# Will this change to a Trainium2 kernel pass its check?

The kernel runs 3 model parts in a row (loftr, wavlm, wan) on the 8 cores of one Trainium2 chip. It is written with Tile and Bass and kept as a source tree under src/, which a build step joins into one file. The check builds it, runs it in the instruction-level simulator with the race detector on, and compares the outputs with a reference. The source before the change passes.

## The change

~~~diff
--- a/src/common/banks.py
+++ b/src/common/banks.py
@@ -17,7 +17,7 @@
     KEYS, VALUES, QUERIES = 2, (3, 4), 5
     SCORES, TURNED, MIX = (0, 1, 2), (3, 4), (0, 1)
     VECTORS, SPARE = 7, 7
-    OUTPUT, SUM, SQUARES, SPARE_NORM = 2, 6, 7, 2
+    OUTPUT, SUM, SQUARES, SPARE_NORM = 2, 6, 7, 5
     FOLD, ROWS = 2, 3
 class Wan:
     MEM_TURNED = (0, 1, 2)
--- a/src/common/norms.py
+++ b/src/common/norms.py
@@ -1,6 +1,13 @@
 from concourse import mybir
 ALU = mybir.AluOpType
 ACT = mybir.ActivationFunctionType
+def residual(h, *, bank, done, base, xb, x, kt, n):
+    nc, dve = h.nc, h.dve
+    view = bank[:, 0 : kt * n].rearrange("p (k n) -> p k n", n=n)
+    dve.wait(h.pe, done)
+    first = dve.up(nc.vector.tensor_tensor(xb, view, base, ALU.add))
+    dve.up(nc.vector.tensor_tensor(x, view, base, ALU.add))
+    return first
 def over_tiles(ap, kt):
     return ap.unsqueeze(1).to_broadcast([ap.shape[0], kt, ap.shape[-1]])
 def center_and_scale(h, *, x, xb, ready, ones, banks, c, sq, rs, out, kt, n, eps, fill=lambda n: None, gaps=(3, 5)):
@@ -13,6 +20,7 @@
     summed = pe.up(ins)
     fill(gaps[0])
     dve.wait(pe, summed)
+    dve.wait(dve, dve.n)
     centred = dve.up(nc.vector.scalar_tensor_tensor(c, over_tiles(b0, kt), -1.0 / d, x, ALU.mult, ALU.add))
     act.wait(dve, centred)
     squared = act.up(nc.scalar.activation(sq, c, ACT.Square))
--- a/src/loftr/close.py
+++ b/src/loftr/close.py
@@ -10,13 +10,11 @@
     matmul.bias_cols(nc, h.bank[Loftr.OUTPUT][:, 0:480], t["l_bias"][0:6, 2, :], k["pick80"], 6, N)
     pe.wait(act, mixed)
     done = pe.up(matmul.weight_cols(nc, h.bank[Loftr.OUTPUT], t["l_wo"], t["l_mixT"], range(KT), 6, N))
-    dve.wait(pe, done)
-    x1 = dve.up(nc.vector.tensor_tensor(t["l_x1"][:, :, :], h.bank[Loftr.OUTPUT][:, 0:480].rearrange("p (k n) -> p k n", n=N), t["l_xT"][:, :, :], ALU.add))
-    act.wait(dve, x1)
-    return x1, act.up(nc.scalar.copy(t["l_x1b"][:, :, :], t["l_x1"][:, :, :]))
+    return norms.residual(
+        h, bank=h.bank[Loftr.OUTPUT], done=done, base=t["l_xT"][:, :, :], xb=t["l_x1b"][:, :, :], x=t["l_x1"][:, :, :], kt=KT, n=N)
 def second_norm(h, k, t, x1b, between):
     norms.center_and_scale(
-        h, x=t["l_x1"][:, :, :], xb=t["l_x1b"], ready=lambda i: i or h.pe.wait(h.act, x1b), ones=k["ones"][:, :],
+        h, x=t["l_x1"][:, :, :], xb=t["l_x1b"], ready=lambda i: i or h.pe.wait(h.dve, x1b), ones=k["ones"][:, :],
         banks=(h.bank[Loftr.SUM], h.bank[Loftr.SQUARES]), c=t["l_c"][:, :, :], sq=t["l_sq"][:, :, :], rs=t["l_rs"][:, :],
         out=t["l_n"][:, :, :], kt=KT, n=N, eps=EPS, fill=filler(h, k, h.bank[Loftr.SPARE]), gaps=(5, 0),
     )
--- a/src/loftr/layer.py
+++ b/src/loftr/layer.py
@@ -64,14 +64,14 @@
         counts = []
         banks = [h.bank[b] for b in Loftr.SOURCES]
         mixed = attend.mix(h, k, t, filler(h, k, h.bank[Loftr.SPARE_LATE]))
-        x1, x1b = close.project(h, k, t, mixed)
+        x1b = close.project(h, k, t, mixed)
         close.second_norm(h, k, t, x1b, lambda: counts.extend(crosskv.project(h, k, n, banks)))
         h.table(GELU)
         crosskv.store(h, n, banks, counts)
         h.pe.holds(*_names(t, "mix", "mixT", "x1b", "sq", "wo", "bias"), n["n_memT"], n["n_wckv"], n["n_bckv"], *h.bank[1:6])
         h.pe.holds(*(k[n] for n in ("ident", "ones", "pick80")))
-        h.dve.holds(*_names(t, "rs", "mix", "x1", "xT", "c", "sq", "n", "h"), k["vecs"], *h.bank[1:6])
-        h.act.holds(*_names(t, "mixT", "x1", "x1b", "c", "sq", "n", "h"), k["vecs"], *h.bank[1:6])
+        h.dve.holds(*_names(t, "rs", "mix", "x1", "x1b", "xT", "c", "sq", "n", "h"), k["vecs"], *h.bank[1:6])
+        h.act.holds(*_names(t, "mixT", "c", "sq", "n", "h"), k["vecs"], *h.bank[1:6])
 def feed_forward(h, k, t):
     with h.section("loftr_mlp"):
         close.feed_forward(h, k, t)
--- a/src/wan/close.py
+++ b/src/wan/close.py
@@ -11,9 +11,8 @@
         bank, turned = h.bank[Wan.FOLD[b]], h.bank[Wan.ROWS[b]]
         done = ffn.fold(h, k, parts=parts[2 * b : 2 * b + 2], bias=t["n_bias"][:, 3, :], bank=bank, first=6 * b)
         cols = slice(6 * b, 6 * b + 6)
-        (have,) = gated(h, t, banks=[bank], done=[done], gate=GATE2 + 6 * b, base=lambda _, c=cols: t["n_x3"][:, c, :], out="n_x2", at=6 * b)
-        act.wait(dve, have)
-        pe.wait(act, act.up(nc.scalar.copy(t["n_y"][:, cols, :], t["n_x2"][:, cols, :])))
+        (have,) = gated(h, t, banks=[bank], done=[done], gate=GATE2 + 6 * b, base=lambda _, c=cols: t["n_x3"][:, c, :], out="n_y", at=6 * b)
+        pe.wait(dve, have)
         view = turned[0:N, 0:384].bitcast(BF16)
         for i in range(6):
             ins = nc.tensor.transpose(view[:, i * 128 : i * 128 + 128], t["n_y"][:, 6 * b + i, :], k["ident"][:, :])
--- a/src/wan/cross.py
+++ b/src/wan/cross.py
@@ -46,11 +46,10 @@
         h, banks=[h.bank[b] for b in Wan.OUTPUT], w=quarters(t, "co"), x=t["n_cmix"], bias=t["n_bias"][:, 2, :], pick=k["pick64"],
         ready=halves(lambda c: pe.wait(*c), cmix))
     x3b = []
-    for b in range(2):
-        cols = slice(6 * b, 6 * b + 6)
-        dve.wait(pe, done[b])
-        x3 = dve.up(nc.vector.tensor_tensor(t["n_x3"][:, cols, :], tiles(h.bank[Wan.OUTPUT[b]]), t["n_x2"][:, cols, :], ALU.add))
-        act.wait(dve, x3)
-        x3b.append(act.up(nc.scalar.copy(t["n_x3b"][:, cols, :], t["n_x3"][:, cols, :])))
-    return x3b
+    for out in ("n_x3b", "n_x3"):
+        for b in range(2):
+            cols = slice(6 * b, 6 * b + 6)
+            dve.wait(pe, done[b])
+            x3b.append(dve.up(nc.vector.tensor_tensor(t[out][:, cols, :], tiles(h.bank[Wan.OUTPUT[b]]), t["n_x2"][:, cols, :], ALU.add)))
+    return x3b[0:2]
 
--- a/src/wan/layer.py
+++ b/src/wan/layer.py
@@ -93,8 +93,8 @@
         h.table(GELU)
         h.pe.holds(*_names(t, "mixB", "bias", "x2b", "sq", "q2p", "k2T", "p2", "pT2", "kv2g", "cmix", "wco0", "wco1", "wco2", "wco3", "x3b"))
         h.pe.holds(k["pick64"], k["ones"], k["ident"], *h.bank)
-        h.act.holds(*_names(t, "x2", "x2b", "sq", "rs", "p2", "neg", "tot", "pT2", "cmix", "x3", "x3b", "c", "n", "mods", "kv2g", "junk", "r2", "gg", "k2T"), *h.bank)
-        h.dve.holds(*_names(t, "mixB", "x2", "mods", "q2p", "rs", "neg", "tot", "p2", "pT2", "cmix", "x3", "c", "n", "kv2g", "gg", "r2", "k2T"), w["w_y"], k["vecs2"], *h.bank)
+        h.act.holds(*_names(t, "sq", "rs", "p2", "neg", "tot", "pT2", "cmix", "c", "n", "mods", "kv2g", "junk", "r2", "gg", "k2T"), *h.bank)
+        h.dve.holds(*_names(t, "mixB", "x2", "x2b", "x3b", "mods", "q2p", "rs", "neg", "tot", "p2", "pT2", "cmix", "x3", "c", "n", "kv2g", "gg", "r2", "k2T"), w["w_y"], k["vecs2"], *h.bank)
 def feed_forward(h, k, t):
     with h.section("wan_ffn"):
         bias = k["vecs2"][:, B_UP : B_UP + 5]
@@ -114,6 +114,6 @@
     with h.section("wan_finish"):
         close.finish(h, k, t)
         h.pe.holds(*_names(t, "parts0", "parts1", "parts2", "parts3", "bias", "y"), k["pick64"], k["ident"], *h.bank[0:4])
-        h.act.holds(*_names(t, "x2", "y"), *h.bank[0:4])
-        h.dve.holds(*_names(t, "x2", "x3", "mods"), *h.bank[0:4])
+        h.act.holds(*h.bank[0:4])
+        h.dve.holds(*_names(t, "x2", "x3", "mods", "y"), *h.bank[0:4])
 
--- a/src/wan/norm.py
+++ b/src/wan/norm.py
@@ -10,7 +10,7 @@
     )
 def second_norm(h, k, t, x3b):
     norms.center_and_scale(
-        h, x=t["n_x3"][:, :, :], xb=t["n_x3b"], ready=lambda i: i % 6 or h.pe.wait(h.act, x3b[i // 6]), ones=k["ones"][:, :],
+        h, x=t["n_x3"][:, :, :], xb=t["n_x3b"], ready=lambda i: i % 6 or h.pe.wait(h.dve, x3b[i // 6]), ones=k["ones"][:, :],
         banks=(h.bank[Wan.SUM], h.bank[Wan.SQUARES]), c=t["n_c"][:, :, :], sq=t["n_sq"][:, :, :], rs=t["n_rs"][:, :],
         out=t["n_n"][:, :, :], kt=KT, n=N, eps=EPS, fill=filler(h, k, h.bank[Wan.SPARE_NORM]), gaps=(5, 8),
     )
--- a/src/wan/output.py
+++ b/src/wan/output.py
@@ -8,20 +8,25 @@
     return bank[:, 0 : 6 * n].rearrange("p (k n) -> p k n", n=n)
 def quarters(t, name):
     return lambda k: t[f"n_w{name}{k // 3}"][:, k % 3, :]
-def gated(h, t, *, banks, done, gate, base, out, at=0):
+def gated(h, t, *, banks, done, gate, base, out, keep=False, at=0):
     nc, dve = h.nc, h.dve
     counts = []
+    cols = [slice(at + 6 * b, at + 6 * b + 6) for b in range(len(banks))]
     for b, bank in enumerate(banks):
-        cols = slice(at + 6 * b, at + 6 * b + 6)
+        g = t["n_mods"][:, gate + 6 * b : gate + 6 * b + 6].unsqueeze(2).to_broadcast([128, 6, N])
         dve.wait(h.pe, done[b])
-        dve.then(nc.vector.tensor_tensor(
-            t[out][:, cols, :], tiles(bank), t["n_mods"][:, gate + 6 * b : gate + 6 * b + 6].unsqueeze(2).to_broadcast([128, 6, N]), ALU.mult))
-        counts.append(dve.up(nc.vector.tensor_tensor(t[out][:, cols, :], t[out][:, cols, :], base(b), ALU.add)))
+        dve.then(nc.vector.tensor_tensor(t["n_x2"][:, cols[b], :], tiles(bank), g, ALU.mult))
+        counts.append(dve.up(nc.vector.tensor_tensor(t[out][:, cols[b], :], t["n_x2"][:, cols[b], :], base(b), ALU.add)))
+    if keep:
+        dve.wait(dve, dve.n)
+        for b in range(len(banks)):
+            ins = nc.vector.tensor_tensor(t["n_x2"][:, cols[b], :], t["n_x2"][:, cols[b], :], base(b), ALU.add)
+        dve.up(ins)
     return counts
 def halves(wait, counts):
     return [lambda c=c: wait(c) for c in counts]
 def output(h, k, t, y):
-    nc, pe, act, dve = h.nc, h.pe, h.act, h.dve
+    nc, pe, dve = h.nc, h.pe, h.dve
     recv = t["n_recv"]
     pairs = recv[:, :, :, :].rearrange("p (j e) a n -> p j e a n", e=2)
     mixB = dve.up(nc.vector.tensor_tensor(t["n_mixB"][:, :, :], pairs[:, :, 0, 1, :], pairs[:, :, 1, 1, :], ALU.add))
@@ -33,10 +38,5 @@
         ready=[lambda: pe.wait(dve, mixB), lambda: None])
     pe.holds(*(t[f"n_wo{q}"] for q in range(4)), t["n_recv"], at=done[1])
     filler(h, k, h.bank[Wan.SPARE_OUTPUT])(3)
-    x2 = gated(h, t, banks=[h.bank[b] for b in Wan.OUTPUT], done=done, gate=GATE1, base=lambda b: y, out="n_x2")
-    counts = []
-    for b in range(2):
-        act.wait(dve, x2[b])
-        counts.append(act.up(nc.scalar.copy(t["n_x2b"][:, 6 * b : 6 * b + 6, :], t["n_x2"][:, 6 * b : 6 * b + 6, :])))
-    return counts
+    return gated(h, t, banks=[h.bank[b] for b in Wan.OUTPUT], done=done, gate=GATE1, base=lambda b: y, out="n_x2b", keep=True)
 
--- a/src/wan/queries.py
+++ b/src/wan/queries.py
@@ -10,7 +10,7 @@
     banks = [h.bank[b] for b in Wan.QUERIES]
     done = matmul.square(
         h, banks=banks, w=quarters(t, "cq"), x=t["n_x2b"], bias=t["n_bias"][:, 1, :], pick=k["pick64"],
-        ready=halves(lambda c: pe.wait(act, c), x2b))
+        ready=halves(lambda c: pe.wait(dve, c), x2b))
     pe.holds(*(t[f"n_wcq{q}"] for q in range(4)), at=done[1])
     total = h.bank[Wan.QUERY_SUM][:, 0:N]
     for b, bank in enumerate(banks):
--- a/src/wavlm/close.py
+++ b/src/wavlm/close.py
@@ -3,39 +3,29 @@
 from src.common import ffn, matmul, norms
 from src.common.warm import filler
 from src.wavlm.config import B_A, B_M, EPS, G_A, G_M, KT, N
-ALU = mybir.AluOpType
 BF16 = mybir.dt.bfloat16
-def _norm(h, k, t, x, xb, count, gain, bias, out):
+def _norm(h, k, t, x, xb, count, gain, bias, outs):
     norms.center_and_scale(
-        h, x=t[x][:, :, :], xb=t[xb], ready=lambda i: i or h.pe.wait(h.act, count), ones=k["ones"][:, :],
+        h, x=t[x][:, :, :], xb=t[xb], ready=lambda i: i or h.pe.wait(h.dve, count), ones=k["ones"][:, :],
         banks=(h.bank[Wavlm.SUM], h.bank[Wavlm.SQUARES]), c=t["w_c"][:, :, :], sq=t["w_sq"][:, :, :], rs=t["w_rs"][:, :],
         out=t["w_c"][:, :, :], kt=KT, n=N, eps=EPS, fill=filler(h, k, h.bank[Wavlm.SPARE_NORM]),
     )
-    return norms.gain_and_bias(h, x=t["w_c"], out=t[out], gain=k["vecs2"][:, gain : gain + KT], bias=k["vecs2"][:, bias : bias + KT], kt=KT)
+    g, b = (k["vecs2"][:, at : at + KT] for at in (gain, bias))
+    for out in outs:
+        norms.gain_and_bias(h, x=t["w_c"], gain=g, bias=b, kt=KT, **out)
 def project(h, k, t, x):
-    nc, pe, act, dve = h.nc, h.pe, h.act, h.dve
     bank = h.bank[Wavlm.OUTPUT]
-    matmul.bias_cols(nc, bank[:, 0:384], t["w_bias"][:, 3, :], k["pick64"], 6, N)
-    done = pe.up(matmul.weight_cols(nc, bank, t["w_wo"], t["w_mixT"], range(KT), 6, N))
-    dve.wait(pe, done)
-    x1 = dve.up(nc.vector.tensor_tensor(t["w_x1"][:, :, :], bank[:, 0:384].rearrange("p (k n) -> p k n", n=N), x, ALU.add))
-    act.wait(dve, x1)
-    x1b = act.up(nc.scalar.copy(t["w_x1b"][:, :, :], t["w_x1"][:, :, :]))
-    have = _norm(h, k, t, "w_x1", "w_x1b", x1b, G_A, B_A, "w_n")
-    act.wait(*have[0])
-    act.wait(*have[1])
-    for c in range(2):
-        act.holds(t[f"w_nb{c}"], at=act.up(nc.scalar.copy(t[f"w_nb{c}"][:, :, :], t["w_n"][:, 3 * c : 3 * c + 3, :])))
+    matmul.bias_cols(h.nc, bank[:, 0:384], t["w_bias"][:, 3, :], k["pick64"], 6, N)
+    done = h.pe.up(matmul.weight_cols(h.nc, bank, t["w_wo"], t["w_mixT"], range(KT), 6, N))
+    x1b = norms.residual(h, bank=bank, done=done, base=x, xb=t["w_x1b"][:, :, :], x=t["w_x1"][:, :, :], kt=KT, n=N)
+    outs = [dict(out=None, chunks=[t["w_nb0"], t["w_nb1"]]), dict(out=t["w_n"])]
+    _norm(h, k, t, "w_x1", "w_x1b", x1b, G_A, B_A, outs)
 def finish(h, k, t):
-    nc, pe, act, dve = h.nc, h.pe, h.act, h.dve
-    bank = h.bank[Wavlm.OUTPUT]
+    bank = h.bank[Wavlm.FOLD]
     done = ffn.fold(h, k, parts=[t["w_parts0"], t["w_parts1"]], bias=t["w_bias"][:, 4, :], bank=bank)
-    dve.wait(pe, done)
-    x2 = dve.up(nc.vector.tensor_tensor(
-        t["w_x2"][:, :, :], bank[:, 0:384].rearrange("p (k n) -> p k n", n=N), t["w_n"][:, :, :], ALU.add))
-    act.wait(dve, x2)
-    x2b = act.up(nc.scalar.copy(t["w_x2b"][:, :, :], t["w_x2"][:, :, :]))
-    _norm(h, k, t, "w_x2", "w_x2b", x2b, G_M, B_M, "w_y")
+    x2b = norms.residual(
+        h, bank=bank, done=done, base=t["w_n"][:, :, :], xb=t["w_x2b"][:, :, :], x=t["w_x2"][:, :, :], kt=KT, n=N)
+    _norm(h, k, t, "w_x2", "w_x2b", x2b, G_M, B_M, [dict(out=t["w_y"])])
 def token_major(h, k, t):
     nc, pe, act = h.nc, h.pe, h.act
     view = h.bank[Wavlm.ROWS][0:N, 0:384].bitcast(BF16)
--- a/src/wavlm/layer.py
+++ b/src/wavlm/layer.py
@@ -30,12 +30,12 @@
         h.dve.holds(*_names(t, "p", "pT", "neg", "sum", "mixT"), *h.bank[0:5])
 def close_attention(h, k, t, src, view):
     with h.section("wavlm_close"):
-        used = [h.bank[2], *h.bank[6:8]]
+        used = [h.bank[2], *h.bank[5:8]]
         close.project(h, k, t, view)
         h.table(GELU)
         h.pe.holds(*_names(t, "mixT", "wo", "bias", "x1b", "sq"), k["pick64"], k["ones"], k["ident"], *used)
-        h.act.holds(*_names(t, "x1", "x1b", "c", "sq", "rs", "n"), k["vecs2"], *used)
-        h.dve.holds(*_names(t, "x1", "c", "rs", "n"), src, k["vecs2"], *used)
+        h.act.holds(*_names(t, "c", "sq", "rs", "n"), k["vecs2"], *used)
+        h.dve.holds(*_names(t, "x1", "x1b", "c", "rs", "n"), src, k["vecs2"], *used)
 def feed_forward(h, k, t):
     with h.section("wavlm_ffn"):
         bias = k["vecs2"][:, B_UP : B_UP + FF_TILES]
@@ -48,11 +48,11 @@
         h.dve.holds(*h.bank)
 def finish(h, k, t):
     with h.section("wavlm_finish"):
-        used = [h.bank[2], *h.bank[6:8]]
+        used = [h.bank[2], *h.bank[5:8]]
         close.finish(h, k, t)
         h.pe.holds(*_names(t, "parts0", "parts1", "bias", "x2b", "sq"), k["pick64"], k["ident"], k["ones"], *used)
-        h.dve.holds(*_names(t, "x2", "n", "c", "rs", "y"), k["vecs2"], *used)
-        h.act.holds(*_names(t, "x2", "x2b", "c", "sq", "rs", "y"), k["vecs2"], *used)
+        h.dve.holds(*_names(t, "x2", "x2b", "n", "c", "rs", "y"), k["vecs2"], *used)
+        h.act.holds(*_names(t, "c", "sq", "rs", "y"), k["vecs2"], *used)
 def rows_out(h, k, t):
     with h.section("wavlm_rows"):
         close.token_major(h, k, t)
~~~

## Review

The change adds waits of the vector engine on itself. This look lists the files of src/.

~~~text
$ wc -l src/*
     1 src/NAME
   206 src/build.py
    26 src/common/arena.py
    43 src/common/attend.py
    37 src/common/banks.py
    66 src/common/consts.py
    28 src/common/direct.py
    60 src/common/exchange.py
    54 src/common/ffn.py
    49 src/common/lanes.py
    41 src/common/matmul.py
    47 src/common/norms.py
    14 src/common/root.py
    13 src/common/softmax.py
    32 src/common/stream.py
    12 src/common/vectors.py
    10 src/common/warm.py
    58 src/loftr/attend.py
    49 src/loftr/close.py
     7 src/loftr/config.py
    88 src/loftr/layer.py
    31 src/loftr/loads.py
    38 src/loftr/plan.py
    68 src/loftr/project.py
    34 src/loftr/states.py
    17 src/main.py
   167 src/schedule.py
    22 src/wan/close.py
    11 src/wan/config.py
    55 src/wan/cross.py
    76 src/wan/crosskv.py
   118 src/wan/layer.py
    70 src/wan/loads.py
    72 src/wan/mod.py
    19 src/wan/norm.py
    41 src/wan/output.py
    78 src/wan/plan.py
    66 src/wan/qkv.py
    30 src/wan/queries.py
    27 src/wan/rope.py
   106 src/wan/selfatt.py
    32 src/wavlm/attend.py
    45 src/wavlm/close.py
     7 src/wavlm/config.py
    11 src/wavlm/exchange.py
    60 src/wavlm/layer.py
    37 src/wavlm/plan.py
    48 src/wavlm/qkv.py
  2327 total
~~~

The listing holds src/common/lanes.py, src/common/norms.py and src/common/banks.py among the files of src/common. This look asks how a lane counts, what up, then, wait and holds emit, and whether a lane waiting on its own count is allowed.

~~~text
$ cat -n src/common/lanes.py | sed -n '1,49p'
1	from contextlib import contextmanager
2	LN_EXP, GELU = "natural_log_exp_and_others", "gelu_apprx_tanh_and_others"
3	class Lane:
4	    def __init__(self, tc, engine, name):
5	        self.e, self.sem, self.n, self.held = engine, tc.alloc_semaphore(name), 0, []
6	    def up(self, ins, by=1):
7	        ins.then_inc(self.sem, by)
8	        self.n += by
9	        return self.n
10	    def then(self, ins):
11	        self.wait(self, self.up(ins))
12	        return self.n
13	    def wait(self, lane, count):
14	        if count:
15	            self.e.wait_ge(lane.sem, count)
16	    def holds(self, *tensors, at=None):
17	        self.held.append((at, [t[:] for t in tensors]))
18	class Hands:
19	    def __init__(self, tc):
20	        self.tc, self.nc = tc, tc.nc
21	        nc = tc.nc
22	        self.pe, self.act, self.dve, self.pool = (
23	            Lane(tc, e, n) for e, n in ((nc.tensor, "pe"), (nc.scalar, "act"), (nc.vector, "dve"), (nc.gpsimd, "pool"))
24	        )
25	        self.sp = Lane(tc, nc.sync, "sp")
26	        self.lanes = [self.pe, self.act, self.dve, self.pool, self.sp]
27	        self._me = {}
28	        self.bank = [nc.alloc_psum_tensor(f"bank{i}", [128, 512]) for i in range(8)]
29	    def me(self, engine):
30	        key = str(engine.engine)
31	        if key not in self._me:
32	            self._me[key] = engine.partition_id()
33	        return self._me[key]
34	    def table(self, name):
35	        self.nc.scalar.preload_act_table_set(name)
36	    @contextmanager
37	    def section(self, name, extra=()):
38	        done = {}
39	        lanes = [*self.lanes, *extra]
40	        for lane in lanes:
41	            lane.n, lane.held = 0, []
42	        with self.tc.tile_critical(name=name, done=done):
43	            yield
44	            for lane in lanes:
45	                assert lane.n or not lane.held, f"{name}: {lane.sem} holds tensors but never counts"
46	                if lane.n:
47	                    done[(lane.sem, lane.n)] = []
48	                for at, tensors in lane.held:
49	                    done.setdefault((lane.sem, at or lane.n), []).extend(tensors)
~~~

The listing puts the changed normalisation helper at src/common/norms.py with 47 lines. This look asks in what order center_and_scale and gain_and_bias issue their waits, and what gain_and_bias does with the arguments out and chunks.

~~~text
$ cat -n src/common/norms.py | sed -n '1,47p'
1	from concourse import mybir
2	ALU = mybir.AluOpType
3	ACT = mybir.ActivationFunctionType
4	def over_tiles(ap, kt):
5	    return ap.unsqueeze(1).to_broadcast([ap.shape[0], kt, ap.shape[-1]])
6	def center_and_scale(h, *, x, xb, ready, ones, banks, c, sq, rs, out, kt, n, eps, fill=lambda n: None, gaps=(3, 5)):
7	    nc, pe, act, dve = h.nc, h.pe, h.act, h.dve
8	    d = float(kt * 128)
9	    b0, b1 = (b[:, 0:n] for b in banks)
10	    for k in range(kt):
11	        ready(k)
12	        ins = nc.tensor.matmul(b0, lhsT=ones, rhs=xb[:, k, :], start=k == 0, stop=k == kt - 1)
13	    summed = pe.up(ins)
14	    fill(gaps[0])
15	    dve.wait(pe, summed)
16	    centred = dve.up(nc.vector.scalar_tensor_tensor(c, over_tiles(b0, kt), -1.0 / d, x, ALU.mult, ALU.add))
17	    act.wait(dve, centred)
18	    squared = act.up(nc.scalar.activation(sq, c, ACT.Square))
19	    pe.wait(act, squared)
20	    for k in range(kt):
21	        ins = nc.tensor.matmul(b1, lhsT=ones, rhs=sq[:, k, :], start=k == 0, stop=k == kt - 1)
22	    act.wait(pe, pe.up(ins))
23	    fill(gaps[1])
24	    scale = rsqrt(h, rs, b1, 1.0 / d, eps)
25	    dve.wait(act, scale)
26	    return dve.up(nc.vector.tensor_tensor(out, c, over_tiles(rs, kt), ALU.mult))
27	def rsqrt(h, out, x, scale, eps, factor=0.0):
28	    h.act.then(h.nc.scalar.activation(out, x, ACT.Ln, bias=eps, scale=scale))
29	    return h.act.up(h.nc.scalar.activation(out, out, ACT.Exp, bias=factor, scale=-0.5))
30	def gain_and_bias(h, *, x, out, gain, bias, kt, chunks=()):
31	    nc, act, dve = h.nc, h.act, h.dve
32	    have = dve.n
33	    act.wait(dve, have)
34	    dve.wait(dve, have)
35	    for k in range(kt):
36	        dst = chunks[k // 3][:, k % 3, :] if chunks else out[:, k, :]
37	        g, b = gain[:, k : k + 1], bias[:, k : k + 1]
38	        if k % 3 == 2:
39	            act.up(nc.scalar.activation(dst, x[:, k, :], ACT.Identity, bias=b, scale=g))
40	        else:
41	            ins = nc.vector.tensor_scalar(dst, x[:, k, :], g, b, ALU.mult, ALU.add)
42	        if k % 3 == 1:
43	            dve.up(ins)
44	        if chunks and k % 3 == 2:
45	            dve.holds(chunks[k // 3], at=dve.n)
46	            act.holds(chunks[k // 3], at=act.n)
47	    return [(dve, dve.n), (act, act.n)]
~~~

The listing gives src/common/banks.py 37 lines, and the change moves one spare bank there from 2 to 5. This look asks which bank numbers each Wan and Wavlm name holds, so that shared banks can be found.

~~~text
$ cat -n src/common/banks.py | sed -n '1,37p'
1	class Loftr:
2	    TOKENS = 0
3	    SUM, SQUARES = 1, 2
4	    KEYS, VALUES, QUERIES = 3, (4, 5), 6
5	    KEYS_TURNED, VECTORS = 7, 7
6	    STATES = (0, 1, 2, 3)
7	    BEFORE = (0, 1)
8	    INSIDE, LATE_VECTORS = (4, 5), 6
9	    MIX, MIX_TURNED = (2, 3), 4
10	    OUTPUT = 5
11	    SOURCES = (3, 4)
12	    UP, DOWN = (6, 7), 0
13	    ROWS = 1
14	    SPARE = 3
15	    SPARE_LATE = 1
16	class Wavlm:
17	    KEYS, VALUES, QUERIES = 2, (3, 4), 5
18	    SCORES, TURNED, MIX = (0, 1, 2), (3, 4), (0, 1)
19	    VECTORS, SPARE = 7, 7
20	    OUTPUT, SUM, SQUARES, SPARE_NORM = 2, 6, 7, 2
21	    FOLD, ROWS = 2, 3
22	class Wan:
23	    MEM_TURNED = (0, 1, 2)
24	    MOD, SLOT_BIAS, TABLES = 6, 5, (4, 5)
25	    SUM, SQUARES = 6, 7
26	    PROJECTED = (0, 1, 2, 3)
27	    KEY_SQUARES, QUERY_SQUARES = 4, 5
28	    VALUES = (6, 7)
29	    KEY_SCALE, QUERY_SCALE = 6, 7
30	    SCORES, PROBS_TURNED = (0, 1, 2, 3, 4, 5), (6, 7)
31	    MIX_A, MIX_B, SPARE = 0, 1, 0
32	    OUTPUT, SPARE_OUTPUT = (2, 3), 5
33	    QUERIES, QUERY_SUM = (5, 6), 7
34	    KEYS_TURNED = (3, 4, 2)
35	    CROSS_SCORES, CROSS_TURNED, CROSS_MIX, SPARE_CROSS = (0, 1, 2), (3, 4), (0, 1), 7
36	    SPARE_NORM = 5
37	    FOLD, ROWS = (0, 1), (2, 3)
~~~

src/common/lanes.py makes a self wait an accepted idiom, and lines 30 to 47 of norms.py accept chunks. Candidate hazards: second residual reads of banks 2 or 5, reads of x2 and x3 without a wait, self-wait counts. This look asks how Wan token_stages orders its calls and which banks and tiles they hold.

~~~text
$ cat -n src/wan/layer.py | sed -n '60,118p'
60	        h.dve.holds(*_names(t, "kq", "bslot"), k["vecs2"], *h.bank[0:6])
61	def values_rope(h, k, t):
62	    with h.section("wan_rope"):
63	        done = []
64	        for i, slot in enumerate((KA, KB, QA, QB)):
65	            done.append(rope.rotate(
66	                h, k, t, at=qkv.AT[slot], n=qkv.WIDTH[slot], bank=h.bank[Wan.PROJECTED[i]], buffer=i % 2, free=done[i - 2] if i > 1 else 0,
67	                table=512 if slot == QB else 0))
68	        qkv.values(h, t)
69	        h.pe.holds(*_names(t, "ng", "wf", "kq"), k["swap"], *h.bank[0:4], *h.bank[6:8])
70	        h.act.holds(t["n_v"], *h.bank[6:8])
71	        h.dve.holds(*_names(t, "kq", "cs", "t1", "t2", "rot"), *h.bank[0:4])
72	def self_attention(h, k, t):
73	    with h.section("wan_selfatt"):
74	        keys, rq = selfatt.scales(h, k, t)
75	        selfatt.attention(h, k, t, keys, rq)
76	        h.pe.holds(*_names(t, "sg", "rot", "p", "v", "pT"), k["ones"], k["ident"], *h.bank)
77	        h.act.holds(*_names(t, "rk", "rq", "p", "neg", "tot", "pT", "send", "bslot"), *h.bank)
78	        h.dve.holds(*_names(t, "rk", "rq", "rot", "p", "neg", "tot", "pT", "send", "bslot"), k["percore"], *h.bank)
79	def zeros(h, t):
80	    with h.section("wan_zeros"):
81	        h.nc.gpsimd.memset(t["n_zero"][:, :], 0.0)
82	        h.pool.up(h.nc.gpsimd.memset(t["n_q2p"][:, :, 1:3, :], 0.0))
83	        h.pool.holds(t["n_q2p"], t["n_zero"])
84	def token_stages(h, k, t, w):
85	    with h.section("wan_tokens"):
86	        x2b = output.output(h, k, t, w["w_y"][:, :, :])
87	        normed = crosskv.normal_keys(h, k, t)
88	        q = queries.queries(h, k, t, x2b)
89	        keys = crosskv.turn_keys(h, k, t, [h.bank[b] for b in Wan.KEYS_TURNED], normed)
90	        cmix = cross.cross(h, k, t, q, keys)
91	        x3b = cross.cross_output(h, k, t, cmix)
92	        norm.second_norm(h, k, t, x3b)
93	        h.table(GELU)
94	        h.pe.holds(*_names(t, "mixB", "bias", "x2b", "sq", "q2p", "k2T", "p2", "pT2", "kv2g", "cmix", "wco0", "wco1", "wco2", "wco3", "x3b"))
95	        h.pe.holds(k["pick64"], k["ones"], k["ident"], *h.bank)
96	        h.act.holds(*_names(t, "x2", "x2b", "sq", "rs", "p2", "neg", "tot", "pT2", "cmix", "x3", "x3b", "c", "n", "mods", "kv2g", "junk", "r2", "gg", "k2T"), *h.bank)
97	        h.dve.holds(*_names(t, "mixB", "x2", "mods", "q2p", "rs", "neg", "tot", "p2", "pT2", "cmix", "x3", "c", "n", "kv2g", "gg", "r2", "k2T"), w["w_y"], k["vecs2"], *h.bank)
98	def feed_forward(h, k, t):
99	    with h.section("wan_ffn"):
100	        bias = k["vecs2"][:, B_UP : B_UP + 5]
101	        x = _names(t, *(f"hg{c}" for c in range(4)))
102	        have = ffn.up(h, x=x, w=t["n_wup"], bias=bias, hid=t["n_hid"], tiles=UP_TILES, rows=UP_ROWS, banks=h.bank)
103	        h.pool.wait(h.act, have[0])
104	        for b in range(2):
105	            ins = h.nc.gpsimd.memset(t[f"n_yall{b}"][:, :, :], 0.0)
106	        h.pool.up(ins)
107	        h.pool.holds(*_names(t, "yall0", "yall1"))
108	        part = _names(t, *(f"part{c}" for c in range(4)))
109	        ffn.down(h, hid=t["n_hid"], w=t["n_wdown"], part=part, tiles=UP_TILES, rows=UP_ROWS, banks=h.bank, have=have, reuse=UP_TILES)
110	        h.pe.holds(*x, *_names(t, "wup", "wdown", "hid"), *h.bank)
111	        h.act.holds(t["n_hid"], k["vecs2"], *h.bank)
112	        h.dve.holds(*h.bank)
113	def finish(h, k, t):
114	    with h.section("wan_finish"):
115	        close.finish(h, k, t)
116	        h.pe.holds(*_names(t, "parts0", "parts1", "parts2", "parts3", "bias", "y"), k["pick64"], k["ident"], *h.bank[0:4])
117	        h.act.holds(*_names(t, "x2", "y"), *h.bank[0:4])
118	        h.dve.holds(*_names(t, "x2", "x3", "mods"), *h.bank[0:4])
~~~

Inside src/wan/output.py, n_x2 is now written once before n_x2b and once more after it. This look asks what the old gated code and output code waited for, and where n_recv and mixB are read.

~~~text
$ cat -n src/wan/output.py | sed -n '1,41p'
1	from concourse import mybir
2	from src.common import matmul
3	from src.common.banks import Wan
4	from src.common.warm import filler
5	from src.wan.config import GATE1, N
6	ALU = mybir.AluOpType
7	def tiles(bank, n=N):
8	    return bank[:, 0 : 6 * n].rearrange("p (k n) -> p k n", n=n)
9	def quarters(t, name):
10	    return lambda k: t[f"n_w{name}{k // 3}"][:, k % 3, :]
11	def gated(h, t, *, banks, done, gate, base, out, at=0):
12	    nc, dve = h.nc, h.dve
13	    counts = []
14	    for b, bank in enumerate(banks):
15	        cols = slice(at + 6 * b, at + 6 * b + 6)
16	        dve.wait(h.pe, done[b])
17	        dve.then(nc.vector.tensor_tensor(
18	            t[out][:, cols, :], tiles(bank), t["n_mods"][:, gate + 6 * b : gate + 6 * b + 6].unsqueeze(2).to_broadcast([128, 6, N]), ALU.mult))
19	        counts.append(dve.up(nc.vector.tensor_tensor(t[out][:, cols, :], t[out][:, cols, :], base(b), ALU.add)))
20	    return counts
21	def halves(wait, counts):
22	    return [lambda c=c: wait(c) for c in counts]
23	def output(h, k, t, y):
24	    nc, pe, act, dve = h.nc, h.pe, h.act, h.dve
25	    recv = t["n_recv"]
26	    pairs = recv[:, :, :, :].rearrange("p (j e) a n -> p j e a n", e=2)
27	    mixB = dve.up(nc.vector.tensor_tensor(t["n_mixB"][:, :, :], pairs[:, :, 0, 1, :], pairs[:, :, 1, 1, :], ALU.add))
28	    def mix(head):
29	        j, i = divmod(head, 3)
30	        return t["n_mixB"][:, j, :] if i == 1 else recv[:, 2 * j + i // 2, 0, :]
31	    done = matmul.square(
32	        h, banks=[h.bank[b] for b in Wan.OUTPUT], w=quarters(t, "o"), x=mix, bias=t["n_bias"][:, 0, :], pick=k["pick64"],
33	        ready=[lambda: pe.wait(dve, mixB), lambda: None])
34	    pe.holds(*(t[f"n_wo{q}"] for q in range(4)), t["n_recv"], at=done[1])
35	    filler(h, k, h.bank[Wan.SPARE_OUTPUT])(3)
36	    x2 = gated(h, t, banks=[h.bank[b] for b in Wan.OUTPUT], done=done, gate=GATE1, base=lambda b: y, out="n_x2")
37	    counts = []
38	    for b in range(2):
39	        act.wait(dve, x2[b])
40	        counts.append(act.up(nc.scalar.copy(t["n_x2b"][:, 6 * b : 6 * b + 6, :], t["n_x2"][:, 6 * b : 6 * b + 6, :])))
41	    return counts
~~~

The later read of n_x2 lies in src/wan/cross.py, where x3b and x3 are written from banks 2 and 3. This look asks which waits of the vector engine lie between the n_x2 write and that read.

~~~text
$ cat -n src/wan/cross.py | sed -n '1,55p'
1	from concourse import mybir
2	from src.common import attend, matmul
3	from src.common.banks import Wan
4	from src.common.warm import filler
5	from src.wan.config import N
6	from src.wan.crosskv import pieces
7	from src.wan.output import halves, quarters, tiles
8	ALU = mybir.AluOpType
9	def cross(h, k, t, q, keys):
10	    have = []
11	    nc, pe, act, dve = h.nc, h.pe, h.act, h.dve
12	    pe.wait(dve, q)
13	    def score(pair, out):
14	        if pair % 2 == 0:
15	            pe.wait(*keys[pair // 2])
16	        for hh in range(2):
17	            ins = nc.tensor.matmul(
18	                out, lhsT=t["n_q2p"][:, pair, 2 * hh : 2 * hh + 2, :], rhs=t["n_k2T"][:, 2 * pair + hh, :],
19	                start=hh == 0, stop=hh == 1, skip_group_check=True,
20	            )
21	        return ins
22	    done = attend.weights(
23	        h, k, score=score, banks=[h.bank[b] for b in Wan.CROSS_SCORES], p=t["n_p2"], pT=t["n_pT2"], neg=t["n_neg"], total=t["n_tot"], turn_banks=[h.bank[b] for b in Wan.CROSS_TURNED],
24	        fill=filler(h, k, h.bank[Wan.SPARE_CROSS]),
25	    )
26	    for part in range(2):
27	        bank = h.bank[Wan.CROSS_MIX[part]]
28	        pe.wait(*done[part])
29	        for i in range(6):
30	            head = part * 6 + i
31	            for rt in range(2):
32	                q = t["n_pT2"][:, (head // 2) * 2 + rt, (head % 2) * N : (head % 2) * N + N]
33	                for core, c, width, row in pieces(head):
34	                    ins = nc.tensor.matmul(
35	                        bank[row : row + width, i * N : i * N + N], lhsT=t["n_kv2g"][:, core, rt, 1, c : c + width], rhs=q,
36	                        start=rt == 0, stop=rt == 1, skip_group_check=True,
37	                    )
38	        mixed = pe.up(ins)
39	        lane, copy = (act, nc.scalar.copy) if part else (dve, nc.vector.tensor_copy)
40	        lane.wait(pe, mixed)
41	        have.append((lane, lane.up(copy(t["n_cmix"][:, part * 6 : part * 6 + 6, :], tiles(bank)))))
42	    return have
43	def cross_output(h, k, t, cmix):
44	    nc, pe, act, dve = h.nc, h.pe, h.act, h.dve
45	    done = matmul.square(
46	        h, banks=[h.bank[b] for b in Wan.OUTPUT], w=quarters(t, "co"), x=t["n_cmix"], bias=t["n_bias"][:, 2, :], pick=k["pick64"],
47	        ready=halves(lambda c: pe.wait(*c), cmix))
48	    x3b = []
49	    for b in range(2):
50	        cols = slice(6 * b, 6 * b + 6)
51	        dve.wait(pe, done[b])
52	        x3 = dve.up(nc.vector.tensor_tensor(t["n_x3"][:, cols, :], tiles(h.bank[Wan.OUTPUT[b]]), t["n_x2"][:, cols, :], ALU.add))
53	        act.wait(dve, x3)
54	        x3b.append(act.up(nc.scalar.copy(t["n_x3b"][:, cols, :], t["n_x3"][:, cols, :])))
55	    return x3b
~~~

The query stage now waits on vector counts for n_x2b. This look asks which lanes src/wan/queries.py uses and whether it reads n_x2 or n_x2b anywhere else.

~~~text
$ cat -n src/wan/queries.py | sed -n '1,30p'
1	import math
2	from concourse import mybir
3	from src.common import matmul, norms
4	from src.common.banks import Wan
5	from src.wan.config import D, EPS, KT, N, SCALE
6	from src.wan.output import halves, quarters, tiles
7	ALU, ACT = mybir.AluOpType, mybir.ActivationFunctionType
8	def queries(h, k, t, x2b):
9	    nc, pe, act, dve = h.nc, h.pe, h.act, h.dve
10	    banks = [h.bank[b] for b in Wan.QUERIES]
11	    done = matmul.square(
12	        h, banks=banks, w=quarters(t, "cq"), x=t["n_x2b"], bias=t["n_bias"][:, 1, :], pick=k["pick64"],
13	        ready=halves(lambda c: pe.wait(act, c), x2b))
14	    pe.holds(*(t[f"n_wcq{q}"] for q in range(4)), at=done[1])
15	    total = h.bank[Wan.QUERY_SUM][:, 0:N]
16	    for b, bank in enumerate(banks):
17	        act.wait(pe, done[b])
18	        sq = act.up(nc.scalar.activation(t["n_sq"][:, 6 * b : 6 * b + 6, :], tiles(bank), ACT.Square))
19	        pe.wait(act, sq)
20	        for i in range(6):
21	            kk = 6 * b + i
22	            ins = nc.tensor.matmul(total, lhsT=k["ones"][:, :], rhs=t["n_sq"][:, kk, :], start=kk == 0, stop=kk == KT - 1)
23	    act.wait(pe, pe.up(ins))
24	    scale = norms.rsqrt(h, t["n_rs"][:, :], total, 1.0 / D, EPS, factor=math.log(SCALE))
25	    dve.wait(act, scale)
26	    rs = t["n_rs"][:, :].unsqueeze(1).unsqueeze(1).to_broadcast([128, 3, 2, N])
27	    for b, bank in enumerate(banks):
28	        out = t["n_q2p"][:, 3 * b : 3 * b + 3, 0:4:3, :]
29	        ins = nc.vector.tensor_tensor(out, bank[:, 0:384].rearrange("p (a e n) -> p a e n", e=2, n=N), rs, ALU.mult)
30	    return dve.up(ins)
~~~

In Wan, x2b counts follow the multiplies that read banks 2 and 3, and pe.wait(dve, q) at cross.py line 12 covers the later n_x2 write. Whether the filler can disturb a bank that is read a second time depends on src/common/warm.py, listed with ten lines. This look asks which operands, columns and lane the filler matmuls use.

~~~text
$ cat -n src/common/warm.py | sed -n '1,10p'
1	def warm(h, k, bank, count, operand="ident"):
2	    rhs = k[operand][:, :].unsqueeze(1).to_broadcast([128, 4, 128])
3	    for _ in range(count):
4	        ins = h.nc.tensor.matmul(bank[:, :], lhsT=k[operand][:, :], rhs=rhs, start=True, stop=True)
5	    return h.pe.up(ins)
6	def filler(h, k, bank):
7	    def fill(count):
8	        if count:
9	            warm(h, k, bank, count)
10	    return fill
~~~

turn_keys, whose waits have not been printed, writes banks 3, 4 and 2 after the gated stage. This look asks on which engines normal_keys and turn_keys run and what they wait for.

~~~text
$ cat -n src/wan/crosskv.py | sed -n '8,76p'
8	    for b, bank in enumerate(banks):
9	        view = bank[:, :].bitcast(BF16)
10	        for i in range(4):
11	            for tt in range(2):
12	                at = i * 256 + tt * 128
13	                src = t["n_mem"][:, tt, (b * 4 + i) * 128 : (b * 4 + i) * 128 + 128]
14	                ins = nc.tensor.transpose(view[:, at : at + 128], src, k["ident"][:, :])
15	        turned = pe.up(ins)
16	        lane, copy = (act, nc.scalar.copy) if b % 2 else (dve, nc.vector.tensor_copy)
17	        lane.wait(pe, turned)
18	        have = lane.up(copy(t["n_memT"][:, b * 4 : b * 4 + 4, :], view.rearrange("p (k r) -> p k r", r=256)))
19	        pe.wait(lane, have)
20	def project(h, k, t, banks):
21	    nc, pe = h.nc, h.pe
22	    counts = []
23	    for tt, bank in enumerate(banks):
24	        out = bank[:, 0:384]
25	        nc.tensor.matmul(out, lhsT=k["ones"][0:1, :], rhs=t["n_bckv"][0:1, :], start=True, stop=False)
26	        for kk in range(12):
27	            ins = nc.tensor.matmul(out, lhsT=t["n_memT"][:, kk, tt * 128 : tt * 128 + 128], rhs=t["n_wckv"][:, kk, :], start=False, stop=kk == 11)
28	        counts.append(pe.up(ins))
29	    return counts
30	def store(h, t, banks, counts):
31	    nc, act, dve = h.nc, h.act, h.dve
32	    for tt, bank in enumerate(banks):
33	        lane, copy = (act, nc.scalar.copy) if tt else (dve, nc.vector.tensor_copy)
34	        lane.wait(h.pe, counts[tt])
35	        lane.holds(t["n_kvs2"], at=lane.up(copy(t["n_kvs2"][:, tt, :, :], bank[:, 0:384].rearrange("p (a c) -> p a c", a=2))))
36	def pieces(head):
37	    core, at = divmod(head * 128, 192)
38	    return [(core, at, 128, 0)] if at <= 64 else [(core, at, 64, 0), (core + 1, 0, 64, 64)]
39	def _rows(t, tt):
40	    return t["n_kv2g"][:, :, tt, 0, :]
41	def normal_keys(h, k, t):
42	    nc, act, dve = h.nc, h.act, h.dve
43	    for tt in range(2):
44	        junk = t["n_junk"][:, :].rearrange("p (r c) -> p r c", r=8)
45	        act.then(nc.scalar.activation(junk, _rows(t, tt), ACT.Square, accum_out=t["n_r2"][:, tt : tt + 1]))
46	    dve.wait(act, norms.rsqrt(h, t["n_r2"][:, :], t["n_r2"][:, :], 1.0 / D, EPS))
47	    for tt in range(2):
48	        ins = nc.vector.tensor_scalar(_rows(t, tt), _rows(t, tt), t["n_r2"][:, tt : tt + 1], None, ALU.mult)
49	    return dve.up(ins)
50	def turn_keys(h, k, t, banks, normed):
51	    have = []
52	    nc, pe, act, dve = h.nc, h.pe, h.act, h.dve
53	    vecs = k["vecs2"]
54	    pe.wait(dve, normed)
55	    act.wait(dve, dve.up(nc.vector.tensor_tensor(t["n_gg"][:, :], vecs[:, G_CQ : G_CQ + 12], vecs[:, G_CK : G_CK + 12], ALU.mult)))
56	    dve.wait(dve, dve.n)
57	    for b, bank in enumerate(banks):
58	        view = bank[:, :].bitcast(BF16)
59	        for i in range(4):
60	            head = b * 4 + i
61	            for tt in range(2):
62	                for core, c, width, row in pieces(head):
63	                    out = view[row : row + width, i * 256 + tt * 128 : i * 256 + tt * 128 + 128]
64	                    ins = nc.tensor.transpose(out, _rows(t, tt)[:, core, c : c + width], k["ident"][:, :])
65	        turned = pe.up(ins)
66	        lane = act if b % 2 else dve
67	        lane.wait(pe, turned)
68	        for i in range(4):
69	            head = b * 4 + i
70	            out, src, g = t["n_k2T"][:, head, :], view[:, i * 256 : i * 256 + 256], t["n_gg"][:, head : head + 1]
71	            if lane is act:
72	                ins = nc.scalar.activation(out, src, ACT.Copy, scale=g)
73	            else:
74	                ins = nc.vector.tensor_scalar(out, src, g, None, ALU.mult)
75	        have.append((lane, lane.up(ins)))
76	    return have
~~~

Warm writes its bank from k ident, turn_keys stands in PE program order behind the query stage, and its line 56 shows the same self wait. This look asks when matmul.square calls the two ready waits.

~~~text
$ cat -n src/common/matmul.py | sed -n '1,41p'
1	def bias_cols(nc, out, bias, pick, tiles, n, first=0):
2	    rows = bias.shape[0]
3	    return nc.tensor.matmul(
4	        out, lhsT=bias, rhs=pick[0:rows, first : first + tiles, 0:n], start=True, stop=False, skip_group_check=True
5	    )
6	def weight_cols(nc, bank, w, x, ks, tiles, n, first=0, wait=None, last=True):
7	    ins = None
8	    for t in range(tiles):
9	        for k in ks:
10	            if wait is not None:
11	                wait(t, k)
12	            ins = nc.tensor.matmul(
13	                bank[:, t * n : (t + 1) * n],
14	                lhsT=(w(k) if callable(w) else w[:, k, :])[:, (first + t) * 128 : (first + t + 1) * 128],
15	                rhs=x(k) if callable(x) else x[:, k, :],
16	                start=False,
17	                stop=last and k == ks[-1],
18	                skip_group_check=True,
19	            )
20	    return ins
21	def token_rows(nc, banks, x, w, bias, ones, kt, n, width, wait=None):
22	    for i, bank in enumerate(banks):
23	        cols = slice(i * width, (i + 1) * width)
24	        out = bank[0:n, 0:width]
25	        nc.tensor.matmul(out, lhsT=ones[0:1, 0:n], rhs=bias[0:1, cols], start=True, stop=False)
26	        for k in range(kt):
27	            if wait is not None:
28	                wait(i, k)
29	            ins = nc.tensor.matmul(out, lhsT=x[:, k, 0:n], rhs=w[:, k, cols], start=False, stop=k == kt - 1)
30	    return ins
31	def square(h, *, banks, w, x, bias, pick, ready, n=64):
32	    counts = []
33	    for b, bank in enumerate(banks):
34	        bias_cols(h.nc, bank[:, 0 : 6 * n], bias, pick, 6, n, first=6 * b)
35	    for half in range(2):
36	        ready[half]()
37	        for b, bank in enumerate(banks):
38	            ins = weight_cols(h.nc, bank, w, x, range(6 * half, 6 * half + 6), 6, n, first=6 * b, last=half == 1)
39	            if half:
40	                counts.append(h.pe.up(ins))
41	    return counts
~~~

The lines of matmul.square call ready[0] and ready[1] before the two halves, which matches x2b counts from the vector engine. No line read states in-order completion on the vector engine, so that point stays likely.

## Verdict

1. The change writes l_x1b, w_x1b, w_x2b and n_x3b on the vector engine before the float32 tile, where the scalar engine copied the float32 tile after one vector add. PE now waits on vector counts.
2. Read of x before its write: the old chain ran through the scalar engine and PE. Now norms.py waits for dve.n before centring, and that count includes the x writes. The same idiom stands at crosskv.py line 56.
3. Second read of the PSUM bank: Wavlm fillers would write bank 2, so SPARE_NORM becomes 5, listed in both sections. Loftr reads bank 5 and fills bank 3; Wan reads 2 and 3 and fills 5.
4. n_x2: turn_keys overwrites banks 3 and 2 only after PE waited on x2b, counted after both multiplies. The keep pass waits for dve.n; cross.py line 12 waits for q, a later count, before n_x2 is read.
5. Holds name the new writers; w_nb0 and w_nb1 get vector and scalar counts inside gain_and_bias.
6. Weightiest: the keep write of half 0 has no increment of its own. queries.py lines 27 to 30 do the like; in-order completion is likely, not read. It should come out harmless.

Forecast: passes.

## The check

~~~text
tile_stack_loftr_wavlm_wan.py: 46 modules, 2162 lines
Relative error of output 0 in the simulator: 3.018e-03
Relative error of output 1 in the simulator: 8.437e-03
Relative error of output 2 in the simulator: 8.076e-03
1 passed
~~~

## What the pass rests on

The check passed, which leaves open why. The self wait in center_and_scale is the candidate, since PE waits for xb and nothing else appears to cover the x write. This look asks which lines of docs/ say that the race detector judges two accesses of one engine.

~~~text
$ grep -rnE '[Rr]ace detector|RaceCondition|same engine|same-engine' docs
(library or docs, not printed)
~~~

The lines of src/common/norms.py have moved with the added helper. This look asks for the exact text of the self wait and its surroundings in the version that passed.

~~~text
$ cat -n src/common/norms.py | sed -n '1,36p'
1	from concourse import mybir
2	ALU = mybir.AluOpType
3	ACT = mybir.ActivationFunctionType
4	def residual(h, *, bank, done, base, xb, x, kt, n):
5	    nc, dve = h.nc, h.dve
6	    view = bank[:, 0 : kt * n].rearrange("p (k n) -> p k n", n=n)
7	    dve.wait(h.pe, done)
8	    first = dve.up(nc.vector.tensor_tensor(xb, view, base, ALU.add))
9	    dve.up(nc.vector.tensor_tensor(x, view, base, ALU.add))
10	    return first
11	def over_tiles(ap, kt):
12	    return ap.unsqueeze(1).to_broadcast([ap.shape[0], kt, ap.shape[-1]])
13	def center_and_scale(h, *, x, xb, ready, ones, banks, c, sq, rs, out, kt, n, eps, fill=lambda n: None, gaps=(3, 5)):
14	    nc, pe, act, dve = h.nc, h.pe, h.act, h.dve
15	    d = float(kt * 128)
16	    b0, b1 = (b[:, 0:n] for b in banks)
17	    for k in range(kt):
18	        ready(k)
19	        ins = nc.tensor.matmul(b0, lhsT=ones, rhs=xb[:, k, :], start=k == 0, stop=k == kt - 1)
20	    summed = pe.up(ins)
21	    fill(gaps[0])
22	    dve.wait(pe, summed)
23	    dve.wait(dve, dve.n)
24	    centred = dve.up(nc.vector.scalar_tensor_tensor(c, over_tiles(b0, kt), -1.0 / d, x, ALU.mult, ALU.add))
25	    act.wait(dve, centred)
26	    squared = act.up(nc.scalar.activation(sq, c, ACT.Square))
27	    pe.wait(act, squared)
28	    for k in range(kt):
29	        ins = nc.tensor.matmul(b1, lhsT=ones, rhs=sq[:, k, :], start=k == 0, stop=k == kt - 1)
30	    act.wait(pe, pe.up(ins))
31	    fill(gaps[1])
32	    scale = rsqrt(h, rs, b1, 1.0 / d, eps)
33	    dve.wait(act, scale)
34	    return dve.up(nc.vector.tensor_tensor(out, c, over_tiles(rs, kt), ALU.mult))
35	def rsqrt(h, out, x, scale, eps, factor=0.0):
36	    h.act.then(h.nc.scalar.activation(out, x, ACT.Ln, bias=eps, scale=scale))
~~~

The norms lines show the self wait at line 23 between the x write of residual and the centring. The docs grep pointed, among other places, to engines/02-vector-engine.md line 325 on a same-engine read after a write and line 333 on when a vector instruction is held. This look asks whether consecutive vector instructions are ordered without a semaphore.

~~~text
$ cat -n docs/trainium-docs/engines/02-vector-engine.md | sed -n '318,335p'
(library or docs, not printed)
~~~

The self wait at src/common/norms.py line 23 appears to be the guard for the float32 tile. Does the race detector report the centring read once that one line is gone?

The wait dve.wait(dve, dve.n) at src/common/norms.py line 23 makes the centring instruction at line 24 wait until the vector engine has finished writing x. PE waits for xb, which residual, or cross_output for n_x3b, counts before x, so dve.wait(pe, summed) at line 22 covers xb and not x. Without line 23 the write of l_x1, w_x1, w_x2 or n_x3 and its read by scalar_tensor_tensor lie on one engine with no wait between them that covers the write. The race detector should report that pair as a data race.

~~~diff
--- a/src/common/norms.py
+++ b/src/common/norms.py
@@ -20,7 +20,6 @@
     summed = pe.up(ins)
     fill(gaps[0])
     dve.wait(pe, summed)
-    dve.wait(dve, dve.n)
     centred = dve.up(nc.vector.scalar_tensor_tensor(c, over_tiles(b0, kt), -1.0 / d, x, ALU.mult, ALU.add))
     act.wait(dve, centred)
     squared = act.up(nc.scalar.activation(sq, c, ACT.Square))
~~~

Data race: RaceCondition from the race detector between the x write of residual at norms.py line 9 and the centring read in center_and_scale, likely first on l_x1 in loftr_close.

~~~text
tile_stack_loftr_wavlm_wan.py: 46 modules, 2161 lines
E   concourse.bass_interp.WorkerRaceCondition: Worker process crashed during simulation: 1 (exit code 1), 2 (exit code 1), 3 (exit code 1), 4 (exit code 1), 5 (exit code 1), 6 (exit code 1), 7 (exit code 1), 8 (exit code 1)
E   Worker 1 raised bass_rust.RaceCondition: Single-core race (core 0)
E   READ(timed_kernel/l_x1_138) without proper synchronization with prior op WRITE(timed_kernel/l_x1_138) which is DVE instruction #39, but this READ is only synchronized with DVE instructions through #38.
E   Prior Instruction I-994 : DVE TensorTensor out=[dt.float32@timed_kernel/l_x1_138_set:[[480, 128], [1, 480]]] in=[dt.float32@bank5_set:[[512, 128], [1, 480]], dt.bfloat16@timed_kernel/l_xT_120_set:[[480, 128], [1, 480]]] op=AluOpType.add  update:S[dve]++1 layer=timed_kernel
E   Current Instruction I-1008 : DVE TensorScalarPtr wait:S[pe]>=31 out=[dt.float32@timed_kernel/l_c_121_set:[[480, 128], [1, 480]]] in=[dt.float32@bank1_set:[[512, 128], [0, 6], [1, 80]], -0.0013020833333333333, dt.float32@timed_kernel/l_x1_138_set:[[480, 128], [1, 480]]] op0=AluOpType.mult reverse0=False op1=AluOpType.add reverse1=False apply_transpose=False is_tensor_scalar_addr=False is_scalar_tensor_tensor=True is_tensor_tensor_scan=False negate_second_output=False  update:S[dve]++1 layer=timed_kernel
E   Prior WRITE AP: PhysicalAccessPattern(ap=[[480, 128], [1, 480]], offset=0, dtype=dt.float32, dynamic_ap_info=None, memref='timed_kernel/l_x1_138', memsetref='timed_kernel/l_x1_138_set', shape_register=None, bass_ap=None)
E   Current READ AP: PhysicalAccessPattern(ap=[[480, 128], [1, 480]], offset=0, dtype=dt.float32, dynamic_ap_info=None, memref='timed_kernel/l_x1_138', memsetref='timed_kernel/l_x1_138_set', shape_register=None, bass_ap=None)
E   Shadow view of prior WRITE:645
E   Shadow view of current READ:645
E   Prior Instruction Traceback:
E     File "test_sim_stack_loftr_wavlm_wan.py", line 1161, in test_tile_stack_loftr_wavlm_wan
E       _rtest()
E     File "test_sim_stack_loftr_wavlm_wan.py", line 867, in test_tile_stack_loftr_wavlm_wan
E       _ret = tile_stack_loftr_wavlm_wan_kernel(tc, ins, outs)
E     File "src/main.py:17, in tile_stack_loftr_wavlm_wan_kernel
E       schedule__run(tc, ins, outs)
E     File "src/schedule.py:163, in schedule__run
E       schedule__loftr_layer(p)
E     File "src/schedule.py:63, in schedule__loftr_layer
E       loftr_layer__closing(h, k, l, n)
E     File "src/loftr/layer.py:67, in loftr_layer__closing
E       x1b = loftr_close__project(h, k, t, mixed)
E     File "src/loftr/close.py:13, in loftr_close__project
E       return common_norms__residual(
E     File "src/common/norms.py:9, in common_norms__residual
E       dve.up(nc.vector.tensor_tensor(x, view, base, common_norms__ALU.add))
E   Current Instruction Traceback:
E     File "test_sim_stack_loftr_wavlm_wan.py", line 1161, in test_tile_stack_loftr_wavlm_wan
E       _rtest()
E     File "test_sim_stack_loftr_wavlm_wan.py", line 867, in test_tile_stack_loftr_wavlm_wan
E       _ret = tile_stack_loftr_wavlm_wan_kernel(tc, ins, outs)
E     File "src/main.py:17, in tile_stack_loftr_wavlm_wan_kernel
E       schedule__run(tc, ins, outs)
E     File "src/schedule.py:163, in schedule__run
E       schedule__loftr_layer(p)
E     File "src/schedule.py:63, in schedule__loftr_layer
E       loftr_layer__closing(h, k, l, n)
E     File "src/loftr/layer.py:68, in loftr_layer__closing
E       loftr_close__second_norm(h, k, t, x1b, lambda: counts.extend(wan_crosskv__project(h, k, n, banks)))
E     File "src/loftr/close.py:16, in loftr_close__second_norm
...
E     File "src/common/norms.py:23, in common_norms__center_and_scale
E       centred = dve.up(nc.vector.scalar_tensor_tensor(c, common_norms__over_tiles(b0, kt), -1.0 / d, x, common_norms__ALU.mult, common_norms__ALU.add))
E   caused by RuntimeError: in instruction I-1008: OpDebugInfo(OpDebugInfoData { op_name: None, tensorizer_id: None, filename: Some("tile_stack_loftr_wavlm_wan.py"), lineno: Some(491), bass_funcname: Some("common_norms__center_and_scale"), kernel_name: Some("test_tile_stack_loftr_wavlm_wan:timed_kernel"), 
E   (The other workers' errors are in this exception's `raised`, and on stderr.)
1 failed
~~~

## Why

In src/common/norms.py, residual counts the write of xb on semaphore dve before the write of x. PE waits for the xb count, so dve.wait(pe, summed) in center_and_scale does not cover x; dve.wait(dve, dve.n) does. With that wait the check passed. Without it, worker 1 raised RaceCondition: the read of l_x1 was synchronized with DVE instructions through #38, while its write was #39. The printed report isolates the wait for l_x1; it does not isolate it for w_x1, w_x2 or n_x3, nor the move of Wavlm's SPARE_NORM to bank 5.

In these runs, the centring read of l_x1 held when its waits reached the count of the l_x1 write, through the scalar copy and PE before the change or directly in the version that passed, and failed when they reached just the count of l_x1b.

Read before the verdict: src/common/lanes.py:1-49, src/common/norms.py:1-47, src/common/banks.py:1-37, src/wan/layer.py:60-118, src/wan/output.py:1-41, src/wan/cross.py:1-55, src/wan/queries.py:1-30, src/common/warm.py:1-10, src/wan/crosskv.py:8-76, src/common/matmul.py:1-41.
